# Will this change to a Trainium2 kernel pass its check?

The kernel runs 3 model parts in a row (falcon3, mt5d, qwen306) on the 8 cores of one Trainium2 chip. It is written with Tile and Bass and kept as a source tree under src/, which a build step joins into one file. The check builds it, runs it in the instruction-level simulator with the race detector on, and compares the outputs with a reference. The source before the change passes.

## The change

~~~diff
--- a/src/common/exchange.py
+++ b/src/common/exchange.py
@@ -33,6 +33,16 @@
             self.cc.remote_dma(slot(rank), src, remote_sem=sem, pid=target.pnc, routing_id=target.rid,
                                dma_engine_mask=route(arm, rank, 0))
         return sem, dst
+    def to_pair(self, dst, slot, src):
+        sem = self.free.pop(0)
+        for arm in self.tc.SwitchCoreId([mybir.EngineType.Pool], n=ARMS):
+            rank, count = arm.logical % 8, 0
+            for to in (rank ^ 1, rank):
+                target = core_of(arm, to)
+                self.cc.remote_dma(slot(rank % 2), src, remote_sem=sem, pid=target.pnc, routing_id=target.rid,
+                                   dma_engine_mask=route(arm, rank, to))
+                count += route(arm, to, rank).bit_count()
+            self.cc.wait_inc(sem, count, acquire=[dst])
     def first_has(self, *arrivals):
         for arm in self.tc.SwitchCoreId([mybir.EngineType.Pool], n=ARMS):
             if arm.logical % 8 == 0:
--- a/src/common/shards.py
+++ b/src/common/shards.py
@@ -1,8 +1,7 @@
 ALL = ("core_a", "core_b", "hbm")
-KV = ("core_a", "core_b")
 def spec():
     falcon3 = {
-        "falcon3_w_q": (None, ALL), "falcon3_w_k": (None, KV), "falcon3_w_v": (None, KV),
+        "falcon3_w_q": (None, ALL), "falcon3_w_k": (None, ALL), "falcon3_w_v": (None, ALL),
         "falcon3_w_o": (None, ALL), "falcon3_g_m": (ALL,),
         "falcon3_w_gate": (None, ALL), "falcon3_w_up": (None, ALL), "falcon3_w_down": (ALL, None),
     }
--- a/src/falcon3/attention.py
+++ b/src/falcon3/attention.py
@@ -35,11 +35,13 @@
         full = k.pe.transpose(b[:, 128 * j:128 * j + 128], p.p[t][:, 128 * j:128 * j + 128], c.ident[:])
     k.V.wait(k.P.up(full))
     turned = k.V.up(k.dve.tensor_copy(p.pT[t][:, 0:t + 1, :], b[:, 0:128 * (t + 1)].rearrange("p (j n) -> p j n", n=128)))
-    k.P.wait(turned, *p.v_in[:t + 1])
-    o = k.bank[4 + t]
+    k.P.wait(turned)
+    o, v = k.bank[4 + t], p.v2[:].rearrange("p i (t d) -> p i t d", t=2)
     for d in range(2):
-        for j in range(t + 1):
-            mm = k.pe.matmul(o[:, 128 * d:128 * d + 128], p.v[:, j, d::2], p.pT[t][:, j, :], start=j == 0, stop=j == t)
+        for i in range(2):
+            for j in range(t + 1):
+                mm = k.pe.matmul(o[64 * i:64 * i + 64, 128 * d:128 * d + 128], v[:, i, j, d::2], p.pT[t][:, j, :], start=j == 0, stop=j == t,
+                                 skip_group_check=True)
     line.wait(k.P.up(mm))
     return line.up(copy(p.mix[t][:], o[:, 0:256]))
 def second(k):
--- a/src/falcon3/front.py
+++ b/src/falcon3/front.py
@@ -46,7 +46,7 @@
     p.factors_in = norms.rsqrt(k, p.small[:, 0:2], p.small[:, 0:2], DIM, ssq)
 def plain_tables(k):
     p, c = k.f, k.c
-    b = k.bank[6].bitcast(BF16)
+    b = k.bank[3].bitcast(BF16)
     k.P.wait(c.rows_in)
     for i, src in enumerate((p.cos_rows, p.sin_rows)):
         for t in range(2):
@@ -64,58 +64,66 @@
     p = k.f
     k.V.wait(p.plain_in, *p.rbc_in)
     return k.V.up(k.dve.tensor_tensor(p.tables[:], p.plain[:], p.rbc[:].unsqueeze(1).to_broadcast([128, 2, 256]), ALU.mult))
-def project(k, name, bank, h):
+def project_q(k, h):
     p = k.f
-    w = getattr(p, "w" + name)
-    k.P.wait(p.w_in[name][h])
-    for j in range(8 * h, 8 * h + 8):
-        k.P.wait(p.xT_in[j // 4])
+    for j in range(8):
         for m in range(2):
-            mm = k.pe.matmul(k.bank[bank][:, 256 * m:256 * m + 256], w[:, j, 128 * m:128 * m + 128], p.xT[:, j, :],
-                             start=j == 0 and m == 0, stop=j == 15, skip_group_check=True)
+            mm = k.pe.matmul(k.bank[4][:, 256 * m:256 * m + 256], p.wq[h][:, j, 128 * m:128 * m + 128], p.xT[:, 8 * h + j, :],
+                             start=h == 0 and j == 0 and m == 0, stop=h == 1 and j == 7, skip_group_check=True)
     return k.P.up(mm)
-def project_v(k, h, t):
+def own_k(k):
     p = k.f
-    k.P.wait(p.w_in["v"][h], p.plain_in, p.rbc_in[0])
-    for j in range(8 * h, 8 * h + 8):
-        mm = k.pe.matmul(k.bank[6 + t][:, 0:256], p.xT[:, j, 128 * t:128 * t + 128], p.wv[:, j, :], start=j == 0, stop=j == 15)
+    for j in range(16):
+        k.P.wait(p.w_in["k"][j // 8], p.xT_in[j // 4])
+        mm = k.pe.matmul(k.bank[5][:, 0:256], p.wk[:, j, :], p.xT[:, j, :], start=j == 0, stop=j == 15)
+    k.V.wait(k.P.up(mm))
+    k.V.up(k.dve.tensor_copy(p.k_own[:], k.bank[5][:, 0:256]))
+def project_v(k):
+    p = k.f
+    for j in range(16):
+        for t in range(2):
+            mm = k.pe.matmul(k.bank[6][:, 128 * t:128 * t + 128], p.xT[:, j, 128 * t:128 * t + 128], p.wv[:, j, :], start=j == 0 and t == 0,
+                             stop=j == 15, skip_group_check=True)
     return k.P.up(mm)
-def take_v(k, t, full):
-    p = k.f
-    k.A.wait(full)
-    p.v_in.append(k.A.up(k.act.activation(p.v[:, t, :], k.bank[6 + t][:, 0:256], ACT.Copy, scale=p.small[:, t:t + 1])))
-def turn(k, bank, out, full, tables, ready, t, line, eng):
+def send_k(k):
+    k.x.to_pair(k.f.k2[:], lambda i: k.f.k2[:, i, :], k.f.k_own[:])
+def send_v(k):
+    k.x.to_pair(k.f.v2[:], lambda i: k.f.v2[:, i, :], k.f.v_own[:].rearrange("p t d -> p (t d)"))
+def turn(k, src, out, ready, tables, t, line, eng):
     p, half = k.f, slice(128 * t, 128 * t + 128)
-    b = k.bank[bank][:].rearrange("p (h n) -> p h n", h=2)[:, :, half]
-    k.V.wait(full, ready)
-    k.dve.tensor_tensor(p.t1[:, :, half], b, tables[:, 0, half].unsqueeze(1).to_broadcast([128, 2, 128]), ALU.mult)
-    both = k.V.up(k.dve.tensor_tensor(p.t2[:, :, half], b, tables[:, 1, half].unsqueeze(1).to_broadcast([128, 2, 128]), ALU.mult))
+    k.V.wait(*ready)
+    k.dve.tensor_tensor(p.t1[:, :, half], src[:, :, half], tables[:, 0, half].unsqueeze(1).to_broadcast([128, 2, 128]), ALU.mult)
+    both = k.V.up(k.dve.tensor_tensor(p.t2[:, :, half], src[:, :, half], tables[:, 1, half].unsqueeze(1).to_broadcast([128, 2, 128]), ALU.mult))
     line.wait(both)
     eng.tensor_tensor(out[:, 0, half], p.t1[:, 0, half], p.t2[:, 1, half], ALU.subtract)
     return line.up(eng.tensor_tensor(out[:, 1, half], p.t1[:, 1, half], p.t2[:, 0, half], ALU.add))
-def run(k):
-    p = k.f
+def first(k):
     warm(k, 7, 5)
     transpose_x(k)
     token_factors(k)
-    project(k, "q", 4, 0)
-    project(k, "k", 5, 0)
+    own_k(k)
+def second(k):
+    p = k.f
+    v = project_v(k)
     plain_tables(k)
-    q = project(k, "q", 4, 1)
+    project_q(k, 0)
     factor_rows(k)
-    kk = project(k, "k", 5, 1)
-    p.q_in = [turn(k, 4, p.q, q, p.plain, p.plain_in, t, k.V, k.dve) for t in range(2)]
-    tables = factor_tables(k)
-    p.k_in = [turn(k, 5, p.k, kk, p.tables, tables, t, line, eng) for t, (line, eng) in enumerate(((k.V, k.dve), (k.G, k.pool)))]
-    project_v(k, 0, 0)
+    p.q_full = project_q(k, 1)
+    k.A.wait(v)
+    for t in range(2):
+        last = k.act.activation(p.v_own[:, t, :], k.bank[6][:, 128 * t:128 * t + 128], ACT.Copy, scale=p.small[:, t:t + 1])
+    k.A.up(last)
+def third(k):
+    p = k.f
+    tables, k2, q = [factor_tables(k)], p.k2, k.bank[4][:].rearrange("p (h n) -> p h n", h=2)
+    p.k_in = [turn(k, k2, p.k, tables, p.tables, 0, k.V, k.dve)]
+    p.q_in = [turn(k, q, p.q, [p.q_full, p.plain_in], p.plain, 0, k.V, k.dve)]
+    p.k_in.append(turn(k, k2, p.k, tables, p.tables, 1, k.G, k.pool))
     exps = attention.scores(k, 0)
+    p.q_in.append(turn(k, q, p.q, [], p.plain, 1, k.G, k.pool))
     rows = attention.weigh(k, 0, exps)
-    project_v(k, 0, 1)
-    ready = attention.maxima(k, 1)
-    p.v_in = []
-    take_v(k, 0, project_v(k, 1, 0))
-    exps = attention.exps(k, 1, ready)
-    attention.mixed(k, 0, rows, k.V, k.dve.tensor_copy)
+    warm(k, 7, 6)
+    attention.mixed(k, 0, rows, k.A, k.act.copy)
+    exps = attention.exps(k, 1, attention.maxima(k, 1))
     p.rows = attention.weigh(k, 1, exps)
-    take_v(k, 1, project_v(k, 1, 1))
 
--- a/src/falcon3/load.py
+++ b/src/falcon3/load.py
@@ -13,13 +13,11 @@
     return dst, src[:, lo:hi]
 def qkv(k):
     p = k.f
-    p.w_in = {"q": [], "k": [], "v": []}
-    for names in ("qk", "v"):
-        for h in range(2):
-            for n in names:
-                w = getattr(p, "w" + n)
-                src = k.ins["falcon3_w_" + n].rearrange("(p kt) n -> p kt n", kt=16)
-                p.w_in[n].append(k.w.load(w, w[:, 8 * h:8 * h + 8, :], src[:, 8 * h:8 * h + 8, :]))
+    wk, wv, wq = (k.ins["falcon3_w_" + n].rearrange("(p kt) n -> p kt n", kt=16) for n in "kvq")
+    p.w_in = {"k": [k.w.load(p.wk, p.wk[:, 8 * h:8 * h + 8, :], wk[:, 8 * h:8 * h + 8, :]) for h in range(2)]}
+    k.w.load(p.wv, p.wv[:], wv)
+    for h in range(2):
+        k.w.load(p.wq[h], p.wq[h][:], wq[:, 8 * h:8 * h + 8, :])
 def gain(k):
     p, b = k.f, k.batch[0]
     b.load(p.gain_raw, p.gain_raw[:], k.ins["falcon3_g_a"].rearrange("(p kt) -> p kt", p=128))
--- a/src/falcon3/plan.py
+++ b/src/falcon3/plan.py
@@ -8,7 +8,8 @@
         A = a.region("A")
         self.x_rows = A.take("f_x_rows", [128, 2, 2048], BF16, EARLY)
         self.xT = A.take("f_xT", [128, 16, 256], BF16, EARLY)
-        self.wq, self.wk, self.wv = (A.take(f"f_w{n}", [128, 16, 256], BF16, EARLY) for n in "qkv")
+        self.wq = [A.take(f"f_wq{h}", [128, 8, 256], BF16, EARLY) for h in range(2)]
+        self.wk, self.wv = (A.take(f"f_w{n}", [128, 16, 128], BF16, EARLY) for n in "kv")
         self.wo = A.take("f_wo", [128, 16, 256], BF16, (F_FRONT, F_WO2))
         B = a.region("B0"), a.region("B1")
         self.gate, self.up = ([r.take(f"f_{n}{g}", [128, 4, 1024], BF16, (F_FRONT, F_FFN)) for g in range(4)] for r, n in zip(B, ("gate", "up")))
@@ -27,11 +28,14 @@
             (144, M_SELF), (368, Q_FFN)))]
         self.junk = a.region("E", 8).take("f_junk", [128, 2048], BF16, EARLY)
         S = a.region("S", 0, 8)
-        self.q, self.k, self.v = (S.take(f"f_{n}", [128, 2, 256], BF16, (F_FRONT, F_ATT)) for n in "qkv")
+        self.q, self.k = (S.take(f"f_{n}", [128, 2, 256], BF16, (F_FRONT, F_ATT)) for n in "qk")
+        self.k2, self.v2 = (S.take(f"f_{n}2", [128, 2, 256], BF16, (F_FRONT, F_ATT)) for n in "kv")
         self.mix = [S.take(f"f_mix{t}", [128, 256], BF16, (F_ATT, F_WO2)) for t in range(2)]
         self.x_ownT = S.take("f_x_ownT", [128, 2, 256], BF16, (F_FRONT, F_WO2))
         self.rbc = S.take("f_rbc", [128, 256], F32, (F_FRONT, F_FFN2))
-        self.small = S.take("f_small", [128, 16], F32, (F_FRONT, F_FFN))
+        H = a.region("A", 46)
+        self.small = H.take("f_small", [128, 16], F32, (F_FRONT, F_FFN))
+        self.k_own, self.v_own = H.take("f_k_own", [128, 256], BF16, EARLY), H.take("f_v_own", [128, 2, 128], BF16, EARLY)
         F = a.region("S", 8, 9)
         self.t1, self.t2 = (F.take(f"f_t{i}", [128, 2, 256], F32, EARLY) for i in (1, 2))
         self.tables = F.take("f_tables", [128, 2, 256], F32, EARLY)
--- a/src/schedule.py
+++ b/src/schedule.py
@@ -29,7 +29,13 @@
         load.wo(k)
         load.gate_up(k, 0, "gate")
         k.c.make_rest(k)
-        front.run(k)
+        front.first(k)
+    front.send_k(k)
+    with Section(k):
+        front.second(k)
+    front.send_v(k)
+    with Section(k):
+        front.third(k)
     attention.send(k, 0)
     with Section(k):
         attention.second(k)
@@ -202,8 +208,8 @@
     m.l_norm = Columns(k, m_config.TILES, m_config.LEAD, m_config.DIM, m.l_sq, m.l_r)
     q.norm = Columns(k, q_config.TILES, q_config.SEQ, q_config.DIM, q.sq, q.r)
     k.turner = cache.Turner(k)
-    into = (*f.mix_all, *f.x1_all, f.ssq_all, f.x1_own, *f.part_in, m.h_all, m.r_all, m.part_in, m.l_in, m.next_in, q.sum1, q.sum2)
-    k.x = Exchange(k, 24, [t[:] for t in into] + [t[:, :] for t in (k.y0_all, k.y1_all)])
+    into = (f.k2, f.v2, *f.mix_all, *f.x1_all, f.ssq_all, f.x1_own, *f.part_in, m.h_all, m.r_all, m.part_in, m.l_in, m.next_in, q.sum1, q.sum2)
+    k.x = Exchange(k, 26, [t[:] for t in into] + [t[:, :] for t in (k.y0_all, k.y1_all)])
     with tc.manual_schedule():
         falcon3(k)
         mt5d(k)
~~~

## Review

The change splits the K and V projections between paired cores and adds Exchange.to_pair. This look asks how src/common/exchange.py allots semaphores, registers destinations, and waits for arrivals before the change.

~~~text
$ cat -n src/common/exchange.py | sed -n '1,80p'
1	from concourse import mybir
2	from concourse.libnrt import ArmIdentity, get_dma_mask_from_physical
3	ARMS = 128
4	def core_of(arm, rank):
5	    first = int(arm) - int(arm) % 8
6	    chip = [ArmIdentity(first + q, n=ARMS) for q in range(8)]
7	    return next(a.pa for a in chip if a.logical % 8 == rank)
8	def route(arm, source, target):
9	    return get_dma_mask_from_physical(core_of(arm, source).phys, core_of(arm, target).phys)
10	class Exchange:
11	    def __init__(self, k, sems, shared):
12	        self.tc = k.tc
13	        self.block = k.tc.collective(replica_groups=[list(range(8))], sems=sems, shared_outs=shared)
14	        self.cc = self.block.__enter__()
15	        self.free = list(self.cc.sems)
16	    def send(self, dst, src, late, **pattern):
17	        sem = self.free.pop(0)
18	        arrival = sem, self.cc.remote_dma_broadcast_einops(dst, src, remote_sem=sem, **pattern), dst
19	        if late:
20	            return arrival
21	        self.arrive(arrival)
22	    def arrive(self, arrival, block=False):
23	        sem, inc, dst = arrival
24	        self.cc.wait_inc(sem, inc, acquire=[dst], block_collective=block)
25	    def gather(self, dst, src, pattern, late=False):
26	        return self.send(dst, src, late, repeat=pattern)
27	    def scatter(self, dst, src, pattern):
28	        self.send(dst, src, False, rearrange=pattern)
29	    def to_first(self, dst, slot, src):
30	        sem = self.free.pop(0)
31	        for arm in self.tc.SwitchCoreId([mybir.EngineType.Pool], n=ARMS):
32	            rank, target = arm.logical % 8, core_of(arm, 0)
33	            self.cc.remote_dma(slot(rank), src, remote_sem=sem, pid=target.pnc, routing_id=target.rid,
34	                               dma_engine_mask=route(arm, rank, 0))
35	        return sem, dst
36	    def first_has(self, *arrivals):
37	        for arm in self.tc.SwitchCoreId([mybir.EngineType.Pool], n=ARMS):
38	            if arm.logical % 8 == 0:
39	                for sem, dst in arrivals:
40	                    self.cc.wait_inc(sem, sum(route(arm, r, 0).bit_count() for r in range(8)), acquire=[dst])
41	    def close(self):
42	        self.block.__exit__(None, None, None)
~~~

The source shows one semaphore popped per send and a wait_inc with an acquired destination; to_pair waits inside a SwitchCoreId branch, where to_first leaves its wait to first_has. This look asks what src/schedule.py runs before and after the front section and which sections separate the exchanges.

~~~text
$ cat -n src/schedule.py | sed -n '1,80p'
1	from src.common.consts import Consts
2	from src.common.exchange import Exchange
3	from src.common.kernel import Kernel
4	from src.common.lines import Section
5	from src.common.norms import Columns
6	from src.common.warm import warm
7	from src.falcon3 import attention, down, ffn, front, load, plan, reduce, wo
8	from src.mt5d import attention as m_attention, config as m_config, cross, ffn as m_ffn, lead, load as m_load, memory, out, plan as m_plan, qkv, reduce as m_reduce
9	from src.qwen306 import attention as q_attention, cache, config as q_config, ffn as q_ffn, load as q_load, plan as q_plan, qkv as q_qkv
10	LN_EXP, SILU, GELU = "natural_log_exp_and_others", "silu_and_others", "gelu_apprx_tanh_and_others"
11	def tables(k, name):
12	    k.act.preload_act_table_set(name)
13	def falcon3(k):
14	    p = k.f
15	    with Section(k):
16	        tables(k, LN_EXP)
17	        k.w.depth = 6
18	        load.x(k)
19	        k.c.make(k)
20	        load.gain(k)
21	        load.turn_rows(k)
22	        k.c.load(k)
23	        k.rank = k.pool.partition_id()
24	        load.own_x(k)
25	        k.c.load_core(k)
26	        load.qkv(k)
27	        k.sp_rank = k.sp.partition_id()
28	        k.head = k.sp_rank % m_config.ACTIVE
29	        load.wo(k)
30	        load.gate_up(k, 0, "gate")
31	        k.c.make_rest(k)
32	        front.run(k)
33	    attention.send(k, 0)
34	    with Section(k):
35	        attention.second(k)
36	    attention.send(k, 1)
37	    with Section(k):
38	        k.c.turn_cols(k, k.bank[6])
39	        front.own_x(k)
40	        warm(k, 4, 11)
41	    for t in range(2):
42	        with Section(k):
43	            if t == 0:
44	                k.w.hold_sent(p.mix[1])
45	                load.gate_up(k, 0, "up", 0, 1)
46	            wo.run(k, t)
47	        wo.send(k, t)
48	    with Section(k):
49	        wo.squares(k)
50	        wo.residual(k)
51	        warm(k, 4, 14)
52	    wo.send_squares(k)
53	    wo.send_residual(k)
54	    with Section(k):
55	        k.w.hold_sent(p.x1g[1])
56	        k.w.depth = 4
57	        load.gate_up(k, 0, "up", 1, 2)
58	        load.gate_up(k, 1)
59	        ffn.start(k)
60	        for group in (2, 3):
61	            load.gate_up(k, group)
62	        load.down(k, 0, 4)
63	        k.w.depth = 6
64	        ffn.finish(k, lambda: tables(k, SILU))
65	        down.first(k)
66	        down.product(k, (4, 5))
67	        m_load.self_attention(k)
68	        k.w.depth = 4
69	        load.down(k, 1, 4)
70	        load.down(k, 2, 4)
71	    down.send(k)
72	def mt5d(k):
73	    p = k.m
74	    with Section(k):
75	        qkv.masks(k)
76	        down.others(k, 6)
77	        down.product(k, (6,))
78	    with Section(k):
79	        tables(k, LN_EXP)
80	        qkv.begin(k, reduce.add_up(k, 4))
~~~

This look asks how the front, before the change, waits for its weights, PSUM banks and tables.

~~~text
$ cat -n src/falcon3/front.py | sed -n '1,80p'
1	from src.common import norms
2	from src.common.arena import BF16
3	from src.common.kernel import ACT, ALU
4	from src.common.warm import warm
5	from src.falcon3 import attention
6	from src.falcon3.config import DIM, SCALE
7	def transpose_x(k):
8	    p, c = k.f, k.c
9	    p.xT_in, free = [], {}
10	    for i in range(8):
11	        t, q = i // 4, i % 4
12	        b = k.bank[q].bitcast(BF16)
13	        k.P.wait(p.x_in[t], c.ident_in, free.get(q))
14	        for m in range(4):
15	            full = k.pe.transpose(b[:, 128 * m:128 * m + 128], p.x_rows[:, t, 4 * q + m::16], c.ident[:])
16	        full = k.P.up(full)
17	        out = p.xT[:, 4 * q:4 * q + 4, 128 * t:128 * t + 128]
18	        if i % 2 == 0:
19	            k.V.wait(full, p.gain_in)
20	            gain = p.gain[:, 4 * q:4 * q + 4].unsqueeze(2).to_broadcast([128, 4, 128])
21	            free[q] = k.V.up(k.dve.tensor_tensor(out, b[:, 0:512].rearrange("p (m n) -> p m n", m=4), gain, ALU.mult))
22	        else:
23	            k.A.wait(full, p.gain_in)
24	            for m in range(4):
25	                last = k.act.activation(out[:, m, :], b[:, 128 * m:128 * m + 128], ACT.Copy, scale=p.gain[:, 4 * q + m:4 * q + m + 1])
26	            free[q] = k.A.up(last)
27	        if t:
28	            p.xT_in.append(free[q])
29	def own_x(k):
30	    p = k.f
31	    b = k.bank[3].bitcast(BF16)
32	    k.P.wait(k.c.core_in)
33	    for m in range(2):
34	        for t in range(2):
35	            full = k.pe.transpose(b[:, 256 * m + 128 * t:256 * m + 128 * t + 128], p.x_own[:, t, m::2], k.c.ident[:])
36	    k.A.wait(k.P.up(full))
37	    k.V.wait(k.c.cols_in, k.A.up(k.act.copy(p.x_ownT[:], b[:, 0:512].rearrange("p (m n) -> p m n", m=2))))
38	    gain = k.c.col("falcon3_g_m").rearrange("p r m -> p (r m)").unsqueeze(2).to_broadcast([128, 2, 256])
39	    k.V.up(k.dve.tensor_tensor(p.x_gained[:], p.x_ownT[:], gain, ALU.mult))
40	def token_factors(k):
41	    p, ssq = k.f, None
42	    k.A.wait(k.c.ones_in)
43	    for t in range(2):
44	        k.A.wait(p.x_in[t], ssq)
45	        ssq = k.A.up(k.act.activation(p.junk[:], p.x_rows[:, t, :], ACT.Square, accum_out=p.small[:, t:t + 1]))
46	    p.factors_in = norms.rsqrt(k, p.small[:, 0:2], p.small[:, 0:2], DIM, ssq)
47	def plain_tables(k):
48	    p, c = k.f, k.c
49	    b = k.bank[6].bitcast(BF16)
50	    k.P.wait(c.rows_in)
51	    for i, src in enumerate((p.cos_rows, p.sin_rows)):
52	        for t in range(2):
53	            full = k.pe.transpose(b[:, 256 * i + 128 * t:256 * i + 128 * t + 128], src[:, t, :], c.ident[:])
54	    k.V.wait(k.P.up(full))
55	    out = p.plain[:].rearrange("p i (n t) -> p i t n", t=2)
56	    p.plain_in = k.V.up(k.dve.tensor_copy(out, b[:, 0:512].rearrange("p (i t n) -> p i t n", i=2, t=2)))
57	def factor_rows(k):
58	    p = k.f
59	    k.P.wait(k.c.ones_in, p.xT_in[2])
60	    p.rbc_in = [norms.across(k, p.rbc[:, 128 * t:128 * t + 128], p.small[:, t:t + 1], p.diag, k.bank[bank], t, p.factors_in)
61	                for t, bank in enumerate((7, 2))]
62	    p.scale_in = k.V.up(k.dve.tensor_scalar(p.small[:, 2:4], p.small[:, 0:2], SCALE, None, ALU.mult))
63	def factor_tables(k):
64	    p = k.f
65	    k.V.wait(p.plain_in, *p.rbc_in)
66	    return k.V.up(k.dve.tensor_tensor(p.tables[:], p.plain[:], p.rbc[:].unsqueeze(1).to_broadcast([128, 2, 256]), ALU.mult))
67	def project(k, name, bank, h):
68	    p = k.f
69	    w = getattr(p, "w" + name)
70	    k.P.wait(p.w_in[name][h])
71	    for j in range(8 * h, 8 * h + 8):
72	        k.P.wait(p.xT_in[j // 4])
73	        for m in range(2):
74	            mm = k.pe.matmul(k.bank[bank][:, 256 * m:256 * m + 256], w[:, j, 128 * m:128 * m + 128], p.xT[:, j, :],
75	                             start=j == 0 and m == 0, stop=j == 15, skip_group_check=True)
76	    return k.P.up(mm)
77	def project_v(k, h, t):
78	    p = k.f
79	    k.P.wait(p.w_in["v"][h], p.plain_in, p.rbc_in[0])
80	    for j in range(8 * h, 8 * h + 8):
~~~

This look asks where src/falcon3/plan.py places each tile and over which phases it lives.

~~~text
$ cat -n src/falcon3/plan.py | sed -n '1,70p'
1	from src.common.arena import BF16, F32
2	from src.falcon3.config import DOWN
3	from src.common.stages import F_ATT, F_DOWN, F_FFN, F_FFN2, F_FRONT, F_WO, F_WO2, M_CO, M_FFN, M_MID, M_OUT, M_QKV, M_SELF, Q_FFN, Q_OUT
4	EARLY = (F_FRONT, F_FRONT)
5	class Plan:
6	    def __init__(self, a):
7	        self.ffn_in = {}
8	        A = a.region("A")
9	        self.x_rows = A.take("f_x_rows", [128, 2, 2048], BF16, EARLY)
10	        self.xT = A.take("f_xT", [128, 16, 256], BF16, EARLY)
11	        self.wq, self.wk, self.wv = (A.take(f"f_w{n}", [128, 16, 256], BF16, EARLY) for n in "qkv")
12	        self.wo = A.take("f_wo", [128, 16, 256], BF16, (F_FRONT, F_WO2))
13	        B = a.region("B0"), a.region("B1")
14	        self.gate, self.up = ([r.take(f"f_{n}{g}", [128, 4, 1024], BF16, (F_FRONT, F_FFN)) for g in range(4)] for r, n in zip(B, ("gate", "up")))
15	        C = a.region("C")
16	        self.down_in = [[], [], []]
17	        self.down = [C.take(f"f_down{i}", [128, 8, 128 * (DOWN[i + 1] - DOWN[i])], BF16, (F_FFN, M_CO)) for i in range(3)]
18	        self.x_gained = a.region("C").take("f_x_gained", [128, 2, 256], F32, (F_FRONT, F_WO2))
19	        E = a.region("E")
20	        self.mix_all = [E.take(f"f_mix_all{t}", [128, 8, 256], BF16, (F_ATT, F_WO2)) for t in range(2)]
21	        self.x1_all = [E.take(f"f_x1_all{t}", [128, 8, 256], BF16, (F_WO, F_FFN2)) for t in range(2)]
22	        self.x1_own = E.take("f_x1_own", [128, 8, 64], BF16, (F_WO2, Q_FFN))
23	        self.ssq_all = E.take("f_ssq_all", [8, 256], F32, (F_WO, F_FFN))
24	        self.part_in = [a.region(r, at).take(f"f_part_in{i}", [128, 8, n], BF16, live) for i, (r, at, n, live) in enumerate((
25	            ("E", 0, 144, (F_DOWN, M_QKV)), ("A", 40, 368, (M_CO, Q_FFN))))]
26	        self.part = [a.region("E", 8 + 2.25 * i).take(f"f_part{i}", [128, 8, n], BF16, (F_DOWN, last)) for i, (n, last) in enumerate((
27	            (144, M_SELF), (368, Q_FFN)))]
28	        self.junk = a.region("E", 8).take("f_junk", [128, 2048], BF16, EARLY)
29	        S = a.region("S", 0, 8)
30	        self.q, self.k, self.v = (S.take(f"f_{n}", [128, 2, 256], BF16, (F_FRONT, F_ATT)) for n in "qkv")
31	        self.mix = [S.take(f"f_mix{t}", [128, 256], BF16, (F_ATT, F_WO2)) for t in range(2)]
32	        self.x_ownT = S.take("f_x_ownT", [128, 2, 256], BF16, (F_FRONT, F_WO2))
33	        self.rbc = S.take("f_rbc", [128, 256], F32, (F_FRONT, F_FFN2))
34	        self.small = S.take("f_small", [128, 16], F32, (F_FRONT, F_FFN))
35	        F = a.region("S", 8, 9)
36	        self.t1, self.t2 = (F.take(f"f_t{i}", [128, 2, 256], F32, EARLY) for i in (1, 2))
37	        self.tables = F.take("f_tables", [128, 2, 256], F32, EARLY)
38	        self.cos_rows, self.sin_rows = (F.take(f"f_{n}_rows", [128, 2, 128], BF16, EARLY) for n in ("cos", "sin"))
39	        self.diag = F.take("f_diag", [128, 2, 128], F32, EARLY)
40	        self.gain, self.gain_raw = F.take("f_gain", [128, 16], F32, EARLY), F.take("f_gain_raw", [128, 16], BF16, EARLY)
41	        W = a.region("S", 8, 8)
42	        self.x1f = [W.take(f"f_x1f{t}", [128, 2, 128], F32, (F_WO, F_FFN)) for t in range(2)]
43	        self.x1g = [W.take(f"f_x1g{t}", [128, 256], BF16, (F_WO, F_FFN)) for t in range(2)]
44	        self.sq = [W.take(f"f_sq{t}", [128, 256], BF16, (F_WO, F_WO2)) for t in range(2)]
45	        self.x1b = W.take("f_x1b", [128, 8, 64], BF16, (F_WO, F_FFN))
46	        self.ssq = W.take("f_ssq", [1, 256], F32, (F_WO, F_FFN))
47	        self.diag2 = W.take("f_diag2", [128, 2, 128], F32, (F_WO, F_FFN))
48	        T = a.region("S", 17, 4)
49	        self.p = [T.take(f"f_p{t}", [128, 256], BF16, (F_ATT, F_ATT)) for t in range(2)]
50	        self.pT = [T.take(f"f_pT{t}", [128, 2, 128], BF16, (F_ATT, F_ATT)) for t in range(2)]
51	        self.plain = a.region("S", 20).take("f_plain", [128, 2, 256], BF16, EARLY)
52	        self.x_own = a.region("S", 19).take("f_x_own", [128, 2, 256], BF16, (F_FRONT, F_ATT))
53	        self.hid = a.region("S", 0).take("f_hid", [128, 8, 256], BF16, (F_FFN, M_CO))
54	        self.act = [a.region("S", 4 + 3 * t).take(f"f_act{t}", [128, 256], F32, (F_FFN, F_FFN2)) for t in range(2)]
55	        self.glu = [a.region("S", 16 + 2 * t).take(f"f_glu{t}", [128, 2, 256], F32, (F_FFN, F_FFN2)) for t in range(2)]
56	        Y = a.region("S", 8, 5)
57	        self.y0T = Y.take("f_y0T", [128, 16, 32], BF16, (F_DOWN, Q_OUT))
58	        self.y0r = Y.take("f_y0r", [32, 2048], BF16, (M_OUT, Q_OUT))
~~~

Plan keeps small until F_FFN and puts it with k_own and v_own 46 units into region A, while wo shifts down after the K and V weights halve and rbc shifts up in S. Schedule separates compute sections from sends. The front lines showed the event waits. Open hazards: A and S sharing, lost load waits, PSUM bank overlap, Pool order, remote arrivals. Which regions does every plan place tiles in?

~~~text
$ grep -rnE 'region\(' src
src/qwen306/plan.py:6:        B = a.region("B1")
src/qwen306/plan.py:9:        self.kT = a.region("A", 24).take("q_kT", [128, 16, 512], BF16, (M_CO, Q_ATT))
src/qwen306/plan.py:10:        C = a.region("C")
src/qwen306/plan.py:12:        self.sum1 = a.region("X").take("q_sum1", [128, 8, 128], BF16, (M_CO, Q_OUT))
src/qwen306/plan.py:13:        self.sum2 = a.region("B0", 29.5).take("q_sum2", [128, 8, 128], BF16, (M_CO, Q_OUT))
src/qwen306/plan.py:14:        A = a.region("A")
src/qwen306/plan.py:21:        E = a.region("E", 0, 8)
src/qwen306/plan.py:44:        S = a.region("S", 13, 5)
src/common/arena.py:29:    def region(self, name, at=0.0, size=None):
src/common/consts.py:18:        region = k.arena.region("K")
src/mt5d/plan.py:6:        A = a.region("A", 24, 15)
src/mt5d/plan.py:9:        D = a.region("D")
src/mt5d/plan.py:16:        B = a.region("B0")
src/mt5d/plan.py:39:        S = a.region("S", 4, 4)
src/mt5d/plan.py:50:        S = a.region("S", 13, 8)
src/mt5d/plan.py:56:        S = a.region("S", 13, 8)
src/falcon3/plan.py:8:        A = a.region("A")
src/falcon3/plan.py:13:        B = a.region("B0"), a.region("B1")
src/falcon3/plan.py:15:        C = a.region("C")
src/falcon3/plan.py:18:        self.x_gained = a.region("C").take("f_x_gained", [128, 2, 256], F32, (F_FRONT, F_WO2))
src/falcon3/plan.py:19:        E = a.region("E")
src/falcon3/plan.py:24:        self.part_in = [a.region(r, at).take(f"f_part_in{i}", [128, 8, n], BF16, live) for i, (r, at, n, live) in enumerate((
src/falcon3/plan.py:26:        self.part = [a.region("E", 8 + 2.25 * i).take(f"f_part{i}", [128, 8, n], BF16, (F_DOWN, last)) for i, (n, last) in enumerate((
src/falcon3/plan.py:28:        self.junk = a.region("E", 8).take("f_junk", [128, 2048], BF16, EARLY)
src/falcon3/plan.py:29:        S = a.region("S", 0, 8)
src/falcon3/plan.py:35:        F = a.region("S", 8, 9)
src/falcon3/plan.py:41:        W = a.region("S", 8, 8)
src/falcon3/plan.py:48:        T = a.region("S", 17, 4)
src/falcon3/plan.py:51:        self.plain = a.region("S", 20).take("f_plain", [128, 2, 256], BF16, EARLY)
src/falcon3/plan.py:52:        self.x_own = a.region("S", 19).take("f_x_own", [128, 2, 256], BF16, (F_FRONT, F_ATT))
src/falcon3/plan.py:53:        self.hid = a.region("S", 0).take("f_hid", [128, 8, 256], BF16, (F_FFN, M_CO))
src/falcon3/plan.py:54:        self.act = [a.region("S", 4 + 3 * t).take(f"f_act{t}", [128, 256], F32, (F_FFN, F_FFN2)) for t in range(2)]
src/falcon3/plan.py:55:        self.glu = [a.region("S", 16 + 2 * t).take(f"f_glu{t}", [128, 2, 256], F32, (F_FFN, F_FFN2)) for t in range(2)]
src/falcon3/plan.py:56:        Y = a.region("S", 8, 5)
~~~

This look asks which unit the arena offset uses and what the arena checks about overlapping tiles.

~~~text
$ cat -n src/common/arena.py | sed -n '1,70p'
1	from concourse import mybir
2	KIB = 1024
3	REGIONS = {"K": 7, "A": 48, "B0": 32, "B1": 32, "C": 32, "D": 15, "E": 18, "S": 21, "X": 2.5}
4	F32, BF16 = mybir.dt.float32, mybir.dt.bfloat16
5	SIZE = {F32: 4, BF16: 2}
6	def row_bytes(shape, dtype):
7	    size = SIZE[dtype]
8	    for n in shape[1:]:
9	        size *= n
10	    return size
11	class Arena:
12	    def __init__(self, nc):
13	        self.nc, self.total = nc, int(sum(REGIONS.values()) * KIB)
14	        self.base = -(-nc._sbuf_addr_for_side(None) // 32) * 32
15	        self.slab = nc.alloc_sbuf_tensor("slab", [128, self.total], mybir.dt.uint8)
16	        self.taken, self.constants = [], set()
17	        self.bank = [nc.alloc_psum_tensor(f"bank{i}", [128, 512], F32) for i in range(8)]
18	        self.tensors = {b.name: b for b in self.bank}
19	    def place(self, name, shape, dtype, at, live):
20	        end = at + row_bytes(shape, dtype)
21	        assert at % 32 == 0 and end <= self.total, (name, at, end)
22	        for other, lo, hi, span in self.taken:
23	            apart = at >= hi or end <= lo or live[0] > span[1] or span[0] > live[1]
24	            assert apart, f"{name} {at}..{end} {live} meets {other} {lo}..{hi} {span}"
25	        self.taken.append((name, at, end, live))
26	        t = self.nc.alloc_sbuf_tensor_at(name, list(shape), dtype, offset=self.base + at)
27	        self.tensors[t.name] = t
28	        return t
29	    def region(self, name, at=0.0, size=None):
30	        names = list(REGIONS)
31	        start = int(sum(REGIONS[n] for n in names[:names.index(name)]) * KIB)
32	        end = start + int(REGIONS[name] * KIB)
33	        at = start + int(at * KIB)
34	        return Region(self, at, end if size is None else at + int(size * KIB))
35	class Region:
36	    def __init__(self, arena, at, end):
37	        self.arena, self.at, self.end = arena, at, end
38	    def take(self, name, shape, dtype, live):
39	        t = self.arena.place(name, shape, dtype, self.at, live)
40	        self.at += -(-row_bytes(shape, dtype) // 32) * 32
41	        assert self.at <= self.end, f"{name}: region over by {self.at - self.end}"
42	        return t
~~~

This look asks how a Section, a line wait and a line increment are ordered at section ends.

~~~text
$ cat -n src/common/lines.py | sed -n '1,80p'
1	class Counter:
2	    def __init__(self, k, name):
3	        self.k, self.sem, self.n, self.base, self.clocks = k, k.tc.alloc_semaphore(name), 0, 0, {}
4	        k.counters.append(self)
5	    def up(self, ins, by=1, line=None):
6	        ins.then_inc(self.sem, by)
7	        self.n += by
8	        self.clocks[self.n] = dict(line.seen)
9	        return self, self.n
10	def implies(mark, other):
11	    (who, n), (c, m) = mark, other
12	    return n >= m if who is c else who.clocks[n].get(c, 0) >= m
13	class Line(Counter):
14	    def __init__(self, k, eng, name):
15	        super().__init__(k, name)
16	        self.eng, self.seen, self.name, self.open = eng, {}, name, set()
17	    def up(self, ins):
18	        mark = super().up(ins, 1, self)
19	        for touched in self.open:
20	            self.k.section.touch(mark, *touched)
21	        self.open = set()
22	        return mark
23	    def wait(self, *marks):
24	        for m in marks:
25	            if m is None:
26	                continue
27	            who, n = m
28	            if n > who.base and n > self.seen.get(who, 0):
29	                self.eng.wait_ge(who.sem, n - who.base)
30	                for c, v in (*who.clocks[n].items(), (who, n)):
31	                    self.seen[c] = max(v, self.seen.get(c, 0))
32	class Engine:
33	    def __init__(self, line):
34	        self.line = line
35	    def __getattr__(self, name):
36	        method, line = getattr(self.line.eng, name), self.line
37	        def call(*args, **kw):
38	            named = (("out" if i == 0 else "", a) for i, a in enumerate(args))
39	            for key, a in (*named, *kw.items()):
40	                if hasattr(a, "tensor"):
41	                    line.open.add((a.tensor.name, key in ("out", "accum_out")))
42	            return method(*args, **kw)
43	        return call
44	class Section:
45	    def __init__(self, k):
46	        self.k, self.done, self.last = k, {}, {}
47	    def __enter__(self):
48	        for c in self.k.counters:
49	            c.base = c.n
50	        self.body = self.k.tc.tile_critical(done=self.done)
51	        self.body.__enter__()
52	        self.k.section = self
53	        return self
54	    def touch(self, mark, name, writes):
55	        who, n = mark
56	        self.last.setdefault((name, writes), {})[who] = n
57	    def marks(self, name):
58	        found = dict(self.last.get((name, True), {}))
59	        if not (found and name in self.k.arena.constants):
60	            for who, n in self.last.get((name, False), {}).items():
61	                found[who] = max(n, found.get(who, 0))
62	        found = list(found.items())
63	        return [m for m in found if not any(implies(o, m) for o in found if o is not m)]
64	    def __exit__(self, *exc):
65	        if exc[0] is None:
66	            for c in self.k.counters:
67	                if c.n > c.base:
68	                    self.done[c.sem, c.n - c.base] = []
69	                assert not getattr(c, "open", None), f"{c.name}: no mark behind the uses of {c.open}"
70	            for name in dict.fromkeys(name for name, _ in self.last):
71	                for who, n in self.marks(name):
72	                    self.done.setdefault((who.sem, n - who.base), []).append(self.k.arena.tensors[name][:])
73	        self.k.section = None
74	        return self.body.__exit__(*exc)
~~~

This look asks which waits the attention functions called by the front carry, and which PSUM banks they use.

~~~text
$ cat -n src/falcon3/attention.py | sed -n '1,70p'
1	from src.common.arena import BF16
2	from src.common.kernel import ACT, ALU, X
3	def maxima(k, t):
4	    p, c = k.f, k.c
5	    n = 128 * (t + 1)
6	    b = k.bank[t]
7	    k.P.wait(p.q_in[t], *p.k_in[:t + 1])
8	    for d in range(2):
9	        k.pe.matmul(b[:, 0:n], p.q[:, d, 128 * t:128 * t + 128], p.k[:, d, 0:n], start=d == 0, stop=d == 1)
10	    mm = k.pe.matmul(b[:, n - 128:n], c.ident[:], c.causal[:], start=False, stop=True, skip_group_check=True)
11	    m = p.small[:, 4 + 4 * t:5 + 4 * t]
12	    k.V.wait(k.P.up(mm))
13	    k.V.wait(k.V.up(k.dve.reduce_max(m, b[:, 0:n], X)))
14	    return k.V.up(k.dve.tensor_scalar(m, m, p.small[:, 2 + t:3 + t], -1.0, ALU.mult, ALU.mult))
15	def exps(k, t, ready):
16	    p = k.f
17	    n = 128 * (t + 1)
18	    m, r = (p.small[:, i + 4 * t:i + 1 + 4 * t] for i in (4, 5))
19	    k.A.wait(ready)
20	    return k.A.up(k.act.activation(p.p[t][:, 0:n], k.bank[t][:, 0:n], ACT.Exp, bias=m, scale=p.small[:, 2 + t:3 + t], accum_out=r))
21	def scores(k, t):
22	    return exps(k, t, maxima(k, t))
23	def weigh(k, t, exps):
24	    p = k.f
25	    n = 128 * (t + 1)
26	    r = p.small[:, 5 + 4 * t:6 + 4 * t]
27	    k.V.wait(exps)
28	    k.V.wait(k.V.up(k.dve.reciprocal(r, r)))
29	    return k.V.up(k.dve.tensor_scalar(p.p[t][:, 0:n], p.p[t][:, 0:n], r, None, ALU.mult))
30	def mixed(k, t, rows, line, copy):
31	    p, c = k.f, k.c
32	    b = k.bank[2 + t].bitcast(BF16)
33	    k.P.wait(rows)
34	    for j in range(t + 1):
35	        full = k.pe.transpose(b[:, 128 * j:128 * j + 128], p.p[t][:, 128 * j:128 * j + 128], c.ident[:])
36	    k.V.wait(k.P.up(full))
37	    turned = k.V.up(k.dve.tensor_copy(p.pT[t][:, 0:t + 1, :], b[:, 0:128 * (t + 1)].rearrange("p (j n) -> p j n", n=128)))
38	    k.P.wait(turned, *p.v_in[:t + 1])
39	    o = k.bank[4 + t]
40	    for d in range(2):
41	        for j in range(t + 1):
42	            mm = k.pe.matmul(o[:, 128 * d:128 * d + 128], p.v[:, j, d::2], p.pT[t][:, j, :], start=j == 0, stop=j == t)
43	    line.wait(k.P.up(mm))
44	    return line.up(copy(p.mix[t][:], o[:, 0:256]))
45	def second(k):
46	    mixed(k, 1, k.f.rows, k.A, k.act.copy)
47	def send(k, t):
48	    k.x.gather(k.f.mix_all[t][:], k.f.mix[t][:], "R p f -> S p R f")
~~~

This look asks how the old front.run ordered projections, turns and attention.

~~~text
$ cat -n src/falcon3/front.py | sed -n '77,125p'
77	def project_v(k, h, t):
78	    p = k.f
79	    k.P.wait(p.w_in["v"][h], p.plain_in, p.rbc_in[0])
80	    for j in range(8 * h, 8 * h + 8):
81	        mm = k.pe.matmul(k.bank[6 + t][:, 0:256], p.xT[:, j, 128 * t:128 * t + 128], p.wv[:, j, :], start=j == 0, stop=j == 15)
82	    return k.P.up(mm)
83	def take_v(k, t, full):
84	    p = k.f
85	    k.A.wait(full)
86	    p.v_in.append(k.A.up(k.act.activation(p.v[:, t, :], k.bank[6 + t][:, 0:256], ACT.Copy, scale=p.small[:, t:t + 1])))
87	def turn(k, bank, out, full, tables, ready, t, line, eng):
88	    p, half = k.f, slice(128 * t, 128 * t + 128)
89	    b = k.bank[bank][:].rearrange("p (h n) -> p h n", h=2)[:, :, half]
90	    k.V.wait(full, ready)
91	    k.dve.tensor_tensor(p.t1[:, :, half], b, tables[:, 0, half].unsqueeze(1).to_broadcast([128, 2, 128]), ALU.mult)
92	    both = k.V.up(k.dve.tensor_tensor(p.t2[:, :, half], b, tables[:, 1, half].unsqueeze(1).to_broadcast([128, 2, 128]), ALU.mult))
93	    line.wait(both)
94	    eng.tensor_tensor(out[:, 0, half], p.t1[:, 0, half], p.t2[:, 1, half], ALU.subtract)
95	    return line.up(eng.tensor_tensor(out[:, 1, half], p.t1[:, 1, half], p.t2[:, 0, half], ALU.add))
96	def run(k):
97	    p = k.f
98	    warm(k, 7, 5)
99	    transpose_x(k)
100	    token_factors(k)
101	    project(k, "q", 4, 0)
102	    project(k, "k", 5, 0)
103	    plain_tables(k)
104	    q = project(k, "q", 4, 1)
105	    factor_rows(k)
106	    kk = project(k, "k", 5, 1)
107	    p.q_in = [turn(k, 4, p.q, q, p.plain, p.plain_in, t, k.V, k.dve) for t in range(2)]
108	    tables = factor_tables(k)
109	    p.k_in = [turn(k, 5, p.k, kk, p.tables, tables, t, line, eng) for t, (line, eng) in enumerate(((k.V, k.dve), (k.G, k.pool)))]
110	    project_v(k, 0, 0)
111	    exps = attention.scores(k, 0)
112	    rows = attention.weigh(k, 0, exps)
113	    project_v(k, 0, 1)
114	    ready = attention.maxima(k, 1)
115	    p.v_in = []
116	    take_v(k, 0, project_v(k, 1, 0))
117	    exps = attention.exps(k, 1, ready)
118	    attention.mixed(k, 0, rows, k.V, k.dve.tensor_copy)
119	    p.rows = attention.weigh(k, 1, exps)
120	    take_v(k, 1, project_v(k, 1, 1))
~~~

Arena offsets are KiB and Arena.place asserts on byte overlap of live spans; Section closes with per-tensor done marks, and Line.wait skips marks up to the base. The third section lets V write t1 and t2 upper halves for q with an empty ready list, after G was given the same halves for K. This look asks which lines and engines Kernel defines.

~~~text
$ cat -n src/common/kernel.py | sed -n '1,60p'
1	import concourse.bass as bass
2	from concourse import mybir
3	from src.common.arena import BF16, Arena
4	from src.common.lines import Engine, Line
5	from src.common.stream import Batch, Stream
6	ACT = mybir.ActivationFunctionType
7	ALU = mybir.AluOpType
8	X = mybir.AxisListType.X
9	ds = bass.ds
10	class Kernel:
11	    def __init__(self, tc, ins, outs):
12	        self.tc, self.nc, self.ins, self.outs = tc, tc.nc, ins, outs
13	        self.counters, self.section = [], None
14	        nc = tc.nc
15	        self.P, self.A, self.V, self.G, self.S = (Line(self, e, n) for e, n in (
16	            (nc.tensor, "pe"), (nc.scalar, "act"), (nc.vector, "dve"), (nc.gpsimd, "pool"), (nc.sync, "sp")))
17	        self.pe, self.act, self.dve, self.pool = (Engine(line) for line in (self.P, self.A, self.V, self.G))
18	        self.sp = nc.sync
19	        self.arena = Arena(nc)
20	        self.bank = self.arena.bank
21	        self.w = Stream(self)
22	        self.batch = [Batch(self, f"c{i}", line) for i, line in enumerate((self.A, self.A, self.G))]
23	        self.y0_all = nc.dram_tensor("y0_all", [256, 2048], BF16)
24	        self.y1_all = nc.dram_tensor("y1_all", [192, 768], BF16)
~~~

Region A is 48 KiB, S is 21 KiB, Kernel builds its engine lines from Line, and of k_in maxima(k, 0) awaits the first mark alone, beside q_in[0]. Where else in src/ do G marks, k_in or the scratch tiles appear?

~~~text
$ grep -rnE 'k\.G\b|k_in\b|q_in\b|p\.t1|p\.t2|\.v_in|f_t|k\.pool\b' src
src/schedule.py:23:        k.rank = k.pool.partition_id()
src/qwen306/attention.py:7:    k.pool.memset(p.qrow[:], 0.0)
src/qwen306/attention.py:8:    k.pool.memset(p.sum2[:], 0.0)
src/qwen306/attention.py:9:    p.zeroed = k.G.up(k.pool.memset(p.qpad[:], 0.0))
src/qwen306/attention.py:13:    k.P.wait(p.k_in, p.pad_in, p.v_in)
src/qwen306/qkv.py:47:    p.v_in = k.A.up(k.act.activation(p.v[:], v[0:16, 0:128], ACT.Copy, scale=p.col[:]))
src/qwen306/qkv.py:51:    p.k_in = k.V.up(k.dve.tensor_tensor(p.k[:], p.t[:, 32:48], p.ur[:, 32:48], ALU.mult))
src/common/arena.py:15:        self.slab = nc.alloc_sbuf_tensor("slab", [128, self.total], mybir.dt.uint8)
src/common/arena.py:26:        t = self.nc.alloc_sbuf_tensor_at(name, list(shape), dtype, offset=self.base + at)
src/common/consts.py:59:        line, g, v = k.G, k.pool, k.dve
src/common/consts.py:71:            k.G.wait(self.iotas)
src/common/consts.py:74:            k.G.wait(self.iotas)
src/mt5d/cross.py:7:    k.P.wait(p.qk_in)
src/mt5d/cross.py:27:    p.qk_in = qkv.factored(k, p.qk[:, 0:1, :], k.bank[6], 1, q)
src/mt5d/attention.py:13:    k.P.wait(p.qk_in)
src/mt5d/attention.py:63:    k.P.wait(p.v_in)
src/mt5d/qkv.py:29:    p.qk_in = factored(k, p.qk[:], k.bank[0], 2, product(k, p.wk, k.bank[0], 192))
src/mt5d/qkv.py:38:    p.v_in = k.A.up(k.act.copy(p.v[:], b[0:96, 0:256].rearrange("p (u n) -> p u n", u=2)))
src/falcon3/front.py:86:    p.v_in.append(k.A.up(k.act.activation(p.v[:, t, :], k.bank[6 + t][:, 0:256], ACT.Copy, scale=p.small[:, t:t + 1])))
src/falcon3/front.py:91:    k.dve.tensor_tensor(p.t1[:, :, half], b, tables[:, 0, half].unsqueeze(1).to_broadcast([128, 2, 128]), ALU.mult)
src/falcon3/front.py:92:    both = k.V.up(k.dve.tensor_tensor(p.t2[:, :, half], b, tables[:, 1, half].unsqueeze(1).to_broadcast([128, 2, 128]), ALU.mult))
src/falcon3/front.py:94:    eng.tensor_tensor(out[:, 0, half], p.t1[:, 0, half], p.t2[:, 1, half], ALU.subtract)
src/falcon3/front.py:95:    return line.up(eng.tensor_tensor(out[:, 1, half], p.t1[:, 1, half], p.t2[:, 0, half], ALU.add))
src/falcon3/front.py:107:    p.q_in = [turn(k, 4, p.q, q, p.plain, p.plain_in, t, k.V, k.dve) for t in range(2)]
src/falcon3/front.py:109:    p.k_in = [turn(k, 5, p.k, kk, p.tables, tables, t, line, eng) for t, (line, eng) in enumerate(((k.V, k.dve), (k.G, k.pool)))]
src/falcon3/front.py:115:    p.v_in = []
src/falcon3/plan.py:36:        self.t1, self.t2 = (F.take(f"f_t{i}", [128, 2, 256], F32, EARLY) for i in (1, 2))
src/falcon3/plan.py:37:        self.tables = F.take("f_tables", [128, 2, 256], F32, EARLY)
src/falcon3/attention.py:7:    k.P.wait(p.q_in[t], *p.k_in[:t + 1])
src/falcon3/attention.py:38:    k.P.wait(turned, *p.v_in[:t + 1])
src/falcon3/wo.py:20:    p.sq_in = k.A.up(k.act.activation(p.sq[t][:], p.x1f[t][:].rearrange("p m n -> p (m n)"), ACT.Square))
src/falcon3/wo.py:24:    k.P.wait(p.sq_in)
src/falcon3/wo.py:34:    k.G.wait(p.x1_in)
src/falcon3/wo.py:38:            last = k.pool.tensor_copy(dst[:, m, s:s + n // w, at:at + w], src)
src/falcon3/wo.py:39:    k.G.up(last)
~~~

The grep over src/ shows that the only falcon3 consumer of k_in is attention.py line 7. What does the check report on the changed kernel?

## Verdict

1. The change splits K and V between paired cores, sends the halves with to_pair, cuts front.run into three sections and, in third, moves the turn of q half 1 behind scores(0) with Pool (G) adding.
2. Before: both q turns ran on V; K half 1 was the last user of t1 and t2 upper halves, so nothing in front.run overwrote what Pool read.
3. Now: V writes t1 and t2 [:, :, 128:256] for K; Pool waits for both and reads them into p.k. After scores(0), V writes the same halves for q with ready empty.
4. What could order them: maxima(0) makes P wait for q_in[0] and k_in[:1] (attention.py line 7), so K half 0 on V. V then waits for P. The exponential waits for V. None carries the G mark, and Line.wait adds only the given marks. Pool's read and V's write are unordered: this should fire and is decisive.
5. Bank 4: V reads q half 1 before weigh's mark, which P awaits before mixed(0) writes. Closed.
6. SBUF: wo ends at 8+8+8+4+4+8 = 40 KiB; small, k_own and v_own start at 46; part_in at A 40 takes 5.75 KiB. S takes 7 of 8 KiB. Closed.
7. Arrival: each core counts the routes from both senders; slots are declared. The masks, the core pairing behind rank ^ 1, and Tile's order between sections (wq loads, bank 7) were not read: open, weighed lower.

Forecast: data race.

## The check

~~~text
tile_stack_falcon3_mt5d_qwen306.py: 42 modules, 1831 lines
E   concourse.bass_interp.WorkerRaceCondition: Worker process crashed during simulation: 5 (exit code 1), 6 (exit code 1), 7 (exit code 1), 8 (exit code 1)
E   Worker 5 raised bass_rust.RaceCondition: Single-core race (core 4)
E   WRITE(timed_kernel/f_t1_150) without proper synchronization with prior op READ(timed_kernel/f_t1_150) which is DVE instruction #22, but this WRITE is only synchronized with DVE instructions through #21.
E   Prior Instruction I-1371 : DVE TensorTensor wait:S[dve]>=17 out=[dt.bfloat16@timed_kernel/f_k_140_set:[[512, 128], [1, 128]]] in=[dt.float32@timed_kernel/f_t1_150_set:[[512, 128], [1, 128]], dt.float32@timed_kernel/f_t2_151_set+256:[[512, 128], [1, 128]]] op=AluOpType.subtract  layer=timed_kernel
E   Current Instruction I-1373 : DVE TensorTensor wait:S[pe]>=16 out=[dt.float32@timed_kernel/f_t1_150_set:[[512, 128], [256, 2], [1, 128]]] in=[dt.float32@bank4_set:[[512, 128], [256, 2], [1, 128]], dt.bfloat16@timed_kernel/f_plain_171_set:[[512, 128], [0, 2], [1, 128]]] op=AluOpType.mult  layer=timed_kernel
E   Prior READ AP: PhysicalAccessPattern(ap=[[512, 128], [1, 128]], offset=0, dtype=dt.float32, dynamic_ap_info=None, memref='timed_kernel/f_t1_150', memsetref='timed_kernel/f_t1_150_set', shape_register=None, bass_ap=None)
E   Current WRITE AP: PhysicalAccessPattern(ap=[[512, 128], [256, 2], [1, 128]], offset=0, dtype=dt.float32, dynamic_ap_info=None, memref='timed_kernel/f_t1_150', memsetref='timed_kernel/f_t1_150_set', shape_register=None, bass_ap=None)
E   Shadow view of prior READ:268
E   Shadow view of current WRITE:265
E   Prior Instruction Traceback:
E     File "test_sim_stack_falcon3_mt5d_qwen306.py", line 1161, in test_tile_stack_falcon3_mt5d_qwen306
E       _rtest()
E     File "test_sim_stack_falcon3_mt5d_qwen306.py", line 867, in test_tile_stack_falcon3_mt5d_qwen306
E       _ret = tile_stack_falcon3_mt5d_qwen306_kernel(tc, ins, outs)
E     File "src/main.py:6, in tile_stack_falcon3_mt5d_qwen306_kernel
E       schedule__run(tc, ins, outs)
E     File "src/schedule.py:214, in schedule__run
E       schedule__falcon3(k)
E     File "src/schedule.py:38, in schedule__falcon3
E       falcon3_front__third(k)
E     File "src/falcon3/front.py:119, in falcon3_front__third
E       p.k_in = [falcon3_front__turn(k, k2, p.k, tables, p.tables, 0, k.V, k.dve)]
E     File "src/falcon3/front.py:98, in falcon3_front__turn
E       eng.tensor_tensor(out[:, 0, half], p.t1[:, 0, half], p.t2[:, 1, half], common_kernel__ALU.subtract)
E     File "src/common/lines.py:42, in call
E       return method(*args, **kw)
E   Current Instruction Traceback:
E     File "test_sim_stack_falcon3_mt5d_qwen306.py", line 1161, in test_tile_stack_falcon3_mt5d_qwen306
E       _rtest()
E     File "test_sim_stack_falcon3_mt5d_qwen306.py", line 867, in test_tile_stack_falcon3_mt5d_qwen306
E       _ret = tile_stack_falcon3_mt5d_qwen306_kernel(tc, ins, outs)
E     File "src/main.py:6, in tile_stack_falcon3_mt5d_qwen306_kernel
E       schedule__run(tc, ins, outs)
E     File "src/schedule.py:214, in schedule__run
E       schedule__falcon3(k)
E     File "src/schedule.py:38, in schedule__falcon3
E       falcon3_front__third(k)
E     File "src/falcon3/front.py:120, in falcon3_front__third
E       p.q_in = [falcon3_front__turn(k, q, p.q, [p.q_full, p.plain_in], p.plain, 0, k.V, k.dve)]
E     File "src/falcon3/front.py:95, in falcon3_front__turn
...
E     File "src/common/lines.py:42, in call
E       return method(*args, **kw)
E   caused by RuntimeError: in instruction I-1373: OpDebugInfo(OpDebugInfoData { op_name: None, tensorizer_id: None, filename: Some("tile_stack_falcon3_mt5d_qwen306.py"), lineno: Some(88), bass_funcname: Some("common_lines__Engine.__getattr__.<locals>.call"), kernel_name: Some("test_tile_stack_falcon3_mt5d_qwen306:timed_kernel"), 
E   (The other workers' errors are in this exception's `raised`, and on stderr.)
1 failed
~~~

## Finding the cause

The check reports the race on f_t1 in the lower half, between the K turn at front.py line 119 and the q turn at line 120, both on DVE and at offset 0. Which waits stand in the changed front.py, around the turns of third?

~~~text
$ grep -rnE 'wait\(|turn\(|def |_in' src/falcon3/front.py
7:def transpose_x(k):
9:    p.xT_in, free = [], {}
13:        k.P.wait(p.x_in[t], c.ident_in, free.get(q))
19:            k.V.wait(full, p.gain_in)
23:            k.A.wait(full, p.gain_in)
28:            p.xT_in.append(free[q])
29:def own_x(k):
32:    k.P.wait(k.c.core_in)
36:    k.A.wait(k.P.up(full))
37:    k.V.wait(k.c.cols_in, k.A.up(k.act.copy(p.x_ownT[:], b[:, 0:512].rearrange("p (m n) -> p m n", m=2))))
40:def token_factors(k):
42:    k.A.wait(k.c.ones_in)
44:        k.A.wait(p.x_in[t], ssq)
46:    p.factors_in = norms.rsqrt(k, p.small[:, 0:2], p.small[:, 0:2], DIM, ssq)
47:def plain_tables(k):
50:    k.P.wait(c.rows_in)
54:    k.V.wait(k.P.up(full))
56:    p.plain_in = k.V.up(k.dve.tensor_copy(out, b[:, 0:512].rearrange("p (i t n) -> p i t n", i=2, t=2)))
57:def factor_rows(k):
59:    k.P.wait(k.c.ones_in, p.xT_in[2])
60:    p.rbc_in = [norms.across(k, p.rbc[:, 128 * t:128 * t + 128], p.small[:, t:t + 1], p.diag, k.bank[bank], t, p.factors_in)
62:    p.scale_in = k.V.up(k.dve.tensor_scalar(p.small[:, 2:4], p.small[:, 0:2], SCALE, None, ALU.mult))
63:def factor_tables(k):
65:    k.V.wait(p.plain_in, *p.rbc_in)
67:def project_q(k, h):
74:def own_k(k):
77:        k.P.wait(p.w_in["k"][j // 8], p.xT_in[j // 4])
79:    k.V.wait(k.P.up(mm))
81:def project_v(k):
88:def send_k(k):
90:def send_v(k):
92:def turn(k, src, out, ready, tables, t, line, eng):
94:    k.V.wait(*ready)
97:    line.wait(both)
100:def first(k):
105:def second(k):
112:    k.A.wait(v)
116:def third(k):
119:    p.k_in = [turn(k, k2, p.k, tables, p.tables, 0, k.V, k.dve)]
120:    p.q_in = [turn(k, q, p.q, [p.q_full, p.plain_in], p.plain, 0, k.V, k.dve)]
(42 lines in all)
~~~

This look asks which race messages the workers left in check.log.

~~~text
$ grep -rnE 'without proper synchronization|RaceCondition|raised' check.log
34:bass_rust.RaceCondition: Single-core race (core 7)
102:bass_rust.RaceCondition: Single-core race (core 6)
170:bass_rust.RaceCondition: Single-core race (core 4)
238:bass_rust.RaceCondition: Single-core race (core 5)
302:E   concourse.bass_interp.WorkerRaceCondition: Worker process crashed during simulation: 5 (exit code 1), 6 (exit code 1), 7 (exit code 1), 8 (exit code 1)
303:E   Worker 5 raised bass_rust.RaceCondition: Single-core race (core 4)
304:E   WRITE(timed_kernel/f_t1_150) without proper synchronization with prior op READ(timed_kernel/f_t1_150) which is DVE instruction #22, but this WRITE is only synchronized with DVE instructions through #21.
352:E   (The other workers' errors are in this exception's `raised`, and on stderr.)
~~~

The grep of front.py shows that in turn V waits at line 94 for the ready list alone and the adding line waits at line 97, for the products; check.log names a RaceCondition on each of cores 4 to 7, and the grep shows the f_t1 message for core 4. This patch gives each q turn the K mark of its half. Does the check then pass?

The message names a DVE WRITE of f_t1 against the DVE READ by the subtract of the K turn, both at offset 0: the turns at front.py lines 119 and 120. K half 0 reads t1 and t2 on V for its subtract and add; q half 0 then multiplies into the same bytes, but its ready list holds marks of an earlier section, so V has waited through instruction 21 and the read is 22. Before the change, q came first and V waited for factor_tables, marked after q's adds, before K overwrote them. The change turned that order round. The upper halves have the same gap across engines: Pool reads them for K half 1, and the q turn after scores(0), with ready empty, writes them on V.

~~~diff
--- a/src/falcon3/front.py
+++ b/src/falcon3/front.py
@@ -117,10 +117,10 @@
     p = k.f
     tables, k2, q = [factor_tables(k)], p.k2, k.bank[4][:].rearrange("p (h n) -> p h n", h=2)
     p.k_in = [turn(k, k2, p.k, tables, p.tables, 0, k.V, k.dve)]
-    p.q_in = [turn(k, q, p.q, [p.q_full, p.plain_in], p.plain, 0, k.V, k.dve)]
+    p.q_in = [turn(k, q, p.q, [p.q_full, p.plain_in, p.k_in[0]], p.plain, 0, k.V, k.dve)]
     p.k_in.append(turn(k, k2, p.k, tables, p.tables, 1, k.G, k.pool))
     exps = attention.scores(k, 0)
-    p.q_in.append(turn(k, q, p.q, [], p.plain, 1, k.G, k.pool))
+    p.q_in.append(turn(k, q, p.q, [p.k_in[1]], p.plain, 1, k.G, k.pool))
     rows = attention.weigh(k, 0, exps)
     warm(k, 7, 6)
     attention.mixed(k, 0, rows, k.A, k.act.copy)
~~~

Both writes of the scratch halves now follow the marks of the K adds that read them, so the f_t1 race should go, and f_t2 is covered by the same marks. The check likely passes; the sections after third and the numbers were not seen in a run and carry the remaining risk.

~~~text
tile_stack_falcon3_mt5d_qwen306.py: 42 modules, 1831 lines
Relative error of output 0 in the simulator: 4.665e-03
Relative error of output 1 in the simulator: 7.507e-03
Relative error of output 2 in the simulator: 7.596e-03
1 passed
~~~

The fix was run again with one part left out at a time (lines of the changed kernel):
- src/falcon3/front.py:120: needed; without it: E   concourse.bass_interp.WorkerRaceCondition: Worker process crashed during simulation: 3 (exit code 1), 4 (exit code 1), 5 (exit code 1), 6 (exit code 1), 8 (exit code 1)
- src/falcon3/front.py:123: needed; without it: E   concourse.bass_interp.WorkerRaceCondition: Worker process crashed during simulation: 3 (exit code 1), 4 (exit code 1)

## Why

In third of src/falcon3/front.py the K and q turns share f_t1 and f_t2. At line 119 the K turn's subtract on V reads the lower half of f_t1; the q turn at line 120 overwrites it on V without a wait for the K mark, and the check reported a RaceCondition for this pair. In the upper halves Pool reads for K and V writes for q, also without a wait. With p.k_in[0] and p.k_in[1] in the ready lists the check passed; leaving out line 120 or line 123 brought a race error back, though those two outputs as printed name no tile.

In the source before the change and in the version that passed, V overwrote a half of f_t1 and f_t2 used by an earlier turn after waiting for a mark set at or after that turn's adds; the failing version lacked that wait.

Read before the verdict: src/common/exchange.py:1-80, src/schedule.py:1-80, src/falcon3/front.py:1-80, src/falcon3/plan.py:1-70, src/common/arena.py:1-70, src/common/lines.py:1-80, src/falcon3/attention.py:1-70, src/falcon3/front.py:77-125, src/common/kernel.py:1-60.
